# Will this change to a Trainium2 kernel pass its check?

The kernel runs 3 model parts in a row (qformer, siglip, santa) on the 8 cores of one Trainium2 chip. It is written with Tile and Bass and kept as a source tree under src/, which a build step joins into one file. The check builds it, runs it in the instruction-level simulator with the race detector on, and compares the outputs with a reference. The source before the change passes.

## The change

~~~diff
--- a/src/qformer/layer.py
+++ b/src/qformer/layer.py
@@ -131,7 +131,6 @@
         turned.append(third("dve"))
         marks.append(cross.mix(s, plan, CROSS_MIX, 2, turned[2]))
         mixed = selfattn.finish_mix(s, CROSS_MIX, marks, plan.cols_cross[:, 2:4], plan.mix2)
-        preload(s, kit.ACT.Gelu_apprx_tanh)
         s.keep(mixed, plan.mix2)
         s.banks([mixed[0]], 5)
         s.banks([mixed[1]], 6)
@@ -148,6 +147,7 @@
 def feed_forward(kit, plan, wires, stream, pack):
     consts, rows, sums, banks = kit.consts, (0, 1), (4, 7), (5, 6, 0, 1, 2, 3)
     with section(kit, "second_start") as s:
+        preload(s, kit.ACT.Gelu_apprx_tanh)
         warm(s, 2, 3)
         close.residual_turned(s, rows, plan.b_co, plan.x1T)
         warm(s, 2, 3)
@@ -177,7 +177,6 @@
         mlp.down(s, plan, 4, sums, hid[4])
         summed = mlp.down(s, plan, 5, sums, hid[5])
         out = mlp.finish(s, plan, sums, summed)
-        preload(s, kit.ACT.Exp)
         s.keep(out, plan.part)
         s.banks([out[0]], 4)
         s.banks([out[1]], 7)
@@ -191,6 +190,7 @@
 def hand_over(kit, plan, wires, stream):
     consts = kit.consts
     with section(kit, "fold") as s:
+        preload(s, kit.ACT.Exp)
         summed, rows = fold.rows(s, plan, (5, 6))
         gate = s.gate(summed[0])
         s.keep(summed[1:], plan.parts)
--- a/src/siglip/layer.py
+++ b/src/siglip/layer.py
@@ -17,7 +17,6 @@
         q_out, k_out, v_done, scored = attention.project(s, plan, arrived)
         turned, exps, mixed = attention.attend(s, plan, scored, v_done)
         evacuated, copied = attention.send_copies(s, plan, mixed)
-        preload(s, kit.ACT.Gelu_apprx_tanh)
         s.keep(copied, plan.mix_a, plan.mix_b)
         for n, bank in enumerate((1, 2, 5, 6)):
             s.banks([turned[n]], bank)
@@ -34,6 +33,7 @@
 def feed_forward(kit, plan, wires, stream, all_y0):
     rows, sums, banks = (5, 6, 7), (3, 4, 2), (6, 7, 0, 1, 5)
     with section(kit, "siglip_start") as s:
+        preload(s, kit.ACT.Gelu_apprx_tanh)
         picked = close.pick(s, plan, all_y0)
         warm(s, 2, 0)
         close.residual(s, plan, rows, picked, lambda: warm(s, 2, 0))
@@ -57,7 +57,6 @@
         for m in (c.HIDDEN_TILES - 2, c.HIDDEN_TILES - 1):
             summed = mlp.down(s, plan, m, sums, hid[m])
         out = mlp.finish(s, plan, sums, summed)
-        preload(s, kit.ACT.Exp)
         s.keep(out, plan.part)
         for mark, bank in zip(out, sums):
             s.banks([mark], bank)
@@ -68,6 +67,7 @@
     wires.post("parts3", [scatter(plan.parts[:, :], plan.part[:, :], "R (S r) n -> S (R r) n")])
 def hand_over(kit, plan, wires, stream, next_plan):
     with section(kit, "siglip_fold") as s:
+        preload(s, kit.ACT.Exp)
         turned = keys_ahead.turn_keys(s, next_plan, (0, 1), (6, 7))
         pace(s, 5, 0)
         summed, rows = fold.rows(s, plan, (3, 4, 2))
~~~

## Review

The change moves four activation-table preloads from one section to the start of a later one. Where is preload defined, and which lines of src call it?

~~~text
$ grep -rnE 'preload|ACT_TABLE|table' src
src/schedule.py:7:from src.common.matmul import preload
src/schedule.py:72:        preload(s, kit.ACT.Exp, [zeros])
src/common/matmul.py:32:def preload(s, func, after=()):
src/qformer/layer.py:2:from src.common.matmul import pace, preload, warm
src/qformer/layer.py:134:        preload(s, kit.ACT.Gelu_apprx_tanh)
src/qformer/layer.py:180:        preload(s, kit.ACT.Exp)
src/siglip/layer.py:2:from src.common.matmul import pace, preload, warm
src/siglip/layer.py:20:        preload(s, kit.ACT.Gelu_apprx_tanh)
src/siglip/layer.py:60:        preload(s, kit.ACT.Exp)
~~~

The grep showed the definition at src/common/matmul.py line 32 and five call sites, four of which are the moved ones. What does preload read and write, and on which engine does it act?

~~~text
$ cat -n src/common/matmul.py | sed -n '1,70p'
1	from concourse import mybir
2	ALU = mybir.AluOpType
3	ACT = mybir.ActivationFunctionType
4	def chain(s, out, pairs, after=(), start=True, stop=True, each=None):
5	    s.wait("pe", *after)
6	    last = len(pairs) - 1
7	    for i, (lhs_t, rhs) in enumerate(pairs):
8	        if each:
9	            s.wait("pe", each[i])
10	        ins = s.kit.pe.matmul(out, lhs_t, rhs, start=start and i == 0, stop=stop and i == last)
11	    return s.mark("pe", ins)
12	def flips(s, moves, after=(), base=0):
13	    s.wait("pe", *after)
14	    for out, in_ in moves:
15	        rows = slice(base, base + in_.shape[0])
16	        ins = s.kit.pe.transpose(out, in_, s.kit.consts.eye[rows, rows])
17	    return s.mark("pe", ins)
18	def columns(s, bank, pieces, out):
19	    kit = s.kit
20	    for col, first, row in pieces:
21	        spot = kit.f32(bank)[first : first + row.shape[1], col : col + 1]
22	        ins = kit.pe.matmul(spot, row, kit.consts.ones[:, 0:1], start=True, stop=True)
23	    made = s.mark("pe", ins)
24	    return copy(s, "dve", out[:, :], kit.f32(bank)[:, : out.shape[1]], [made])
25	def add_col(s, engine, out, in_, col, after=(), scale=None):
26	    if engine == "act":
27	        return s.op("act", after, s.kit.act.activation, out, in_, ACT.Identity, bias=col)
28	    call = s.engines[engine].tensor_scalar
29	    if scale is None:
30	        return s.op(engine, after, call, out, in_, col, None, ALU.add)
31	    return s.op(engine, after, call, out, in_, col, scale, ALU.add, ALU.mult)
32	def preload(s, func, after=()):
33	    consts = s.kit.consts
34	    mark = s.op("act", after, s.kit.act.activation, consts.spill[:, :], consts.zeros[:, 0:1], func)
35	    s.keep([mark], consts.spill, consts.zeros)
36	    return mark
37	def warm(s, n, bank):
38	    zeros = s.kit.consts.zeros
39	    for _ in range(n):
40	        ins = s.kit.pe.matmul(s.kit.f32(bank), zeros[:, :128], zeros[:, :], start=True, stop=True)
41	    mark = s.mark("pe", ins)
42	    s.keep([mark], zeros)
43	    return mark
44	PAUSE = 400
45	def pace(s, rounds, bank):
46	    kit, zeros = s.kit, s.kit.consts.zeros
47	    if s.count.get("pe"):
48	        s.wait("pe", ("pe", s.count["pe"]))
49	    kit.pe.nop(cycle_cnt=1)
50	    for k in range(rounds):
51	        ins = kit.pe.matmul(kit.f32(bank), zeros[:, :128], zeros[:, :], start=True, stop=True)
52	        if k < rounds - 1:
53	            kit.pe.nop(cycle_cnt=PAUSE)
54	    paced = s.mark("pe", ins)
55	    s.banks([paced], bank)
56	    s.keep([paced], zeros)
57	    return paced
58	def affine_col(s, engine, out, in_, gain, bias, after=()):
59	    if engine == "act":
60	        return s.op("act", after, s.kit.act.activation, out, in_, ACT.Identity, bias=bias, scale=gain)
61	    return s.op(engine, after, s.engines[engine].tensor_scalar, out, in_, gain, bias, ALU.mult, ALU.add)
62	def copy(s, engine, out, in_, after=(), scale=None):
63	    if scale is not None and engine != "act":
64	        return s.op(engine, after, s.engines[engine].tensor_scalar, out, in_, scale, None, ALU.mult)
65	    if engine == "act":
66	        return s.op("act", after, s.kit.act.activation, out, in_, ACT.Copy, scale=1.0 if scale is None else scale)
67	    return s.op(engine, after, s.engines[engine].tensor_copy, out, in_)
~~~

Lines 32 to 36 showed that preload runs an act activation from consts.zeros into consts.spill, counts a mark and registers it through s.keep. Where are section, keep, banks, mark and op defined, and where do spill and zeros live?

~~~text
$ grep -rnE 'def (section|keep|banks|mark|op|wait|gate|need|use)\b|class |spill|contextmanager' src
src/common/norm.py:6:class Stats:
src/common/norm.py:17:class View:
src/common/kit.py:4:class Kit:
src/common/arena.py:17:class Arena:
src/common/stream.py:2:class Stream:
src/common/order.py:1:from contextlib import contextmanager
src/common/order.py:5:class Lines:
src/common/order.py:12:class Section:
src/common/order.py:17:    def mark(self, line, ins, by=1):
src/common/order.py:22:    def wait(self, engine, *marks):
src/common/order.py:28:    def op(self, engine, after, call, *args, **kwargs):
src/common/order.py:31:    def gate(self, *marks):
src/common/order.py:37:    def keep(self, marks, *tensors):
src/common/order.py:46:    def banks(self, marks, *numbers):
src/common/order.py:48:@contextmanager
src/common/order.py:49:def section(kit, name):
src/common/consts.py:4:class Consts:
src/common/consts.py:19:                "spill": ([128, 1], F32),
src/common/consts.py:23:        self.eye32, self.fold32, self.zeros, self.spill = rest
src/common/vectors.py:3:class Pack:
src/common/matmul.py:34:    mark = s.op("act", after, s.kit.act.activation, consts.spill[:, :], consts.zeros[:, 0:1], func)
src/common/matmul.py:35:    s.keep([mark], consts.spill, consts.zeros)
src/common/exchange.py:6:class Exchange:
src/common/softmax.py:6:class Soft:
src/qformer/plan.py:5:class Plan:
src/santa/plan.py:4:class Plan:
src/build.py:43:class Module:
src/build.py:112:            self.edit(n.lineno, line.index(n.name.encode(), line.index(b"class " if isinstance(n, ast.ClassDef) else b"def ", n.col_offset) + 4), n.name, self.prefix + n.name)
src/siglip/plan.py:6:class Plan:
~~~

The class grep pointed to src/common/order.py for Section, mark, wait, op, gate, keep, banks and section. How does a section begin and end, and what do keep, rest and banks tell Tile about the guarded memory?

~~~text
$ cat -n src/common/order.py | sed -n '1,80p'
1	from contextlib import contextmanager
2	ENGINES = ("pe", "act", "dve", "pool")
3	RING = 8
4	VECTORS = 4
5	class Lines:
6	    def __init__(self, tc):
7	        names = [*ENGINES, *(f"load{k}" for k in range(RING)), *(f"vec{k}" for k in range(VECTORS))]
8	        self.semaphores = {name: tc.alloc_semaphore(name) for name in names}
9	        self.gate, self.opened = tc.alloc_semaphore("gate"), 0
10	def whole(tensor):
11	    return tensor[tuple(slice(None) for _ in tensor.shape)]
12	class Section:
13	    def __init__(self, kit, lines, done):
14	        self.kit, self.lines, self.done = kit, lines, done
15	        self.count, self.reached, self.first, self.fixed = {}, {}, None, {}
16	        self.engines = {"pe": kit.pe, "act": kit.act, "dve": kit.dve, "pool": kit.pool, "sp": kit.sp}
17	    def mark(self, line, ins, by=1):
18	        ins.then_inc(self.lines[line], by)
19	        self.count[line] = self.count.get(line, 0) + by
20	        self.first = self.first or (line, self.count[line])
21	        return line, self.count[line]
22	    def wait(self, engine, *marks):
23	        for mark in marks:
24	            line, n = mark
25	            if self.reached.get((engine, line), 0) < n:
26	                self.engines[engine].wait_ge(self.lines[line], n)
27	                self.reached[engine, line] = n
28	    def op(self, engine, after, call, *args, **kwargs):
29	        self.wait(engine, *after)
30	        return self.mark(engine, call(*args, **kwargs))
31	    def gate(self, *marks):
32	        self.wait("pool", *marks)
33	        lines = self.kit.lines
34	        self.kit.pool.nop().then_inc(lines.gate, 1)
35	        lines.opened += 1
36	        return lines.opened
37	    def keep(self, marks, *tensors):
38	        for t in tensors:
39	            if id(t) in self.kit.fixed:
40	                self.fixed[id(t)] = t
41	        for line, n in marks:
42	            more = [whole(t) for t in tensors if id(t) not in self.fixed]
43	            self.done.setdefault((self.lines[line], n), []).extend(more)
44	    def rest(self, *tensors):
45	        self.keep([*self.count.items()], *tensors)
46	    def banks(self, marks, *numbers):
47	        self.keep(marks, *(self.kit.arena.banks[k] for k in numbers))
48	@contextmanager
49	def section(kit, name):
50	    done = {}
51	    with kit.tc.tile_critical(name=name, done=done):
52	        s = Section(kit, kit.lines.semaphores, done)
53	        yield s
54	        s.rest()
55	        if s.fixed:
56	            line, n = s.first
57	            done.setdefault((s.lines[line], n), []).extend(whole(t) for t in s.fixed.values())
~~~

Lines 37 to 57 of src/common/order.py showed that tensors in kit.fixed are released at the section's first mark, which the moved preload now becomes. Line 39 tests membership in kit.fixed. Which tensors are put into fixed, and which lines of src use first, lines.semaphores or spill?

~~~text
$ grep -rnE 'fixed|\.first\b|semaphores|\.lines\b|\.spill|\.done\b|clear|tile_critical' src
src/schedule.py:73:        two.pack.clear(s)
src/schedule.py:78:    kit.fixed = {id(t) for t in kit.consts.read_only}
src/common/kit.py:13:        self.lines = Lines(tc)
src/common/kit.py:17:        self.fixed = set()
src/common/stream.py:9:                kit.sp.wait_ge(kit.lines.gate, gate)
src/common/order.py:8:        self.semaphores = {name: tc.alloc_semaphore(name) for name in names}
src/common/order.py:14:        self.kit, self.lines, self.done = kit, lines, done
src/common/order.py:15:        self.count, self.reached, self.first, self.fixed = {}, {}, None, {}
src/common/order.py:18:        ins.then_inc(self.lines[line], by)
src/common/order.py:20:        self.first = self.first or (line, self.count[line])
src/common/order.py:26:                self.engines[engine].wait_ge(self.lines[line], n)
src/common/order.py:33:        lines = self.kit.lines
src/common/order.py:39:            if id(t) in self.kit.fixed:
src/common/order.py:40:                self.fixed[id(t)] = t
src/common/order.py:42:            more = [whole(t) for t in tensors if id(t) not in self.fixed]
src/common/order.py:43:            self.done.setdefault((self.lines[line], n), []).extend(more)
src/common/order.py:51:    with kit.tc.tile_critical(name=name, done=done):
src/common/order.py:52:        s = Section(kit, kit.lines.semaphores, done)
src/common/order.py:55:        if s.fixed:
src/common/order.py:56:            line, n = s.first
src/common/order.py:57:            done.setdefault((s.lines[line], n), []).extend(whole(t) for t in s.fixed.values())
src/common/consts.py:23:        self.eye32, self.fold32, self.zeros, self.spill = rest
src/common/vectors.py:24:    def clear(self, s):
src/common/matmul.py:34:    mark = s.op("act", after, s.kit.act.activation, consts.spill[:, :], consts.zeros[:, 0:1], func)
src/common/matmul.py:35:    s.keep([mark], consts.spill, consts.zeros)
src/siglip/layer.py:43:        arrived = close.first(s, plan, 0)
~~~

The class grep pointed to src/common/consts.py, where line 19 gives spill a shape. Where do spill and zeros lie, who writes them first, and are they fixed?

~~~text
$ cat -n src/common/consts.py | sed -n '1,60p'
1	from concourse import mybir
2	from src.common.arena import BF16, F32
3	ALU = mybir.AluOpType
4	class Consts:
5	    def __init__(self, kit):
6	        square, row = ([128, 128], BF16), ([1, 512], BF16)
7	        at = kit.line_up(
8	            "const",
9	            {
10	                "eye": square,
11	                "eye4": square,
12	                "ones": row,
13	                "ones4": row,
14	                "fold": ([128, 32], BF16),
15	                "power": ([128, 1], F32),
16	                "eye32": ([128, 128], F32),
17	                "fold32": ([128, 32], F32),
18	                "zeros": ([128, 512], BF16),
19	                "spill": ([128, 1], F32),
20	            },
21	        )
22	        self.eye, self.eye4, self.ones, self.ones4, self.fold, self.power, *rest = at.values()
23	        self.eye32, self.fold32, self.zeros, self.spill = rest
24	        self.read_only = (self.eye, self.eye4, self.ones, self.ones4, self.fold, self.power, self.zeros)
25	        self.close = (self.ones, self.eye, self.power)
26	        self.quarter = (self.ones4, self.eye4)
27	    def fill(self, s):
28	        dve = s.kit.dve
29	        zeros = s.op("dve", (), dve.memset, self.zeros[:, :], 0.0)
30	        s.op("dve", (), dve.memset, self.ones[:, :], 1.0)
31	        s.op("dve", (), dve.memset, self.ones4[:, :], 0.25)
32	        rows = s.op("dve", (), dve.memset, self.power[:, :], -0.5)
33	        s.keep([zeros], self.zeros)
34	        s.keep([rows], self.power, self.ones, self.ones4)
35	        return zeros
36	    def build(self, s):
37	        kit = s.kit
38	        pool, dve, eye32, fold32 = kit.pool, kit.dve, self.eye32[:, :], self.fold32[:, :]
39	        zero = s.op("pool", (), pool.memset, eye32, 0.0)
40	        diagonal = s.op(
41	            "pool", [zero], pool.affine_select,
42	            out=eye32, in_=eye32, compare_op=ALU.not_equal, fill=1.0, base=0, pattern=[[-1, 128]], channel_multiplier=1,
43	        )
44	        eye = s.op("dve", [diagonal], dve.tensor_copy, self.eye[:, :], eye32)
45	        quarter = s.op("dve", (), dve.tensor_scalar, self.eye4[:, :], eye32, 0.25, None, ALU.mult)
46	        grouped = eye32.rearrange("p (g t r) -> p t r g", t=2, g=4)
47	        summed = fold32.rearrange("p (t r) -> p t r", t=2)
48	        sums = s.op("dve", (), dve.tensor_reduce, summed, grouped, mybir.AxisListType.X, ALU.add)
49	        fold = s.op("dve", [sums], dve.tensor_copy, self.fold[:, :], fold32)
50	        s.keep([eye], self.eye)
51	        s.keep([quarter], self.eye4)
52	        s.keep([fold], self.fold, self.fold32, self.eye32)
53	        s.keep([diagonal], self.eye32)
54	        return fold
~~~

Line 24 of src/common/consts.py lists zeros as read-only and line 78 of src/schedule.py makes that list fixed, so spill is not fixed. Line 72 of src/schedule.py holds the first preload. In what order are the sections opened, and what stands between the moved preloads' old and new places?

~~~text
$ cat -n src/schedule.py | sed -n '1,80p'
1	from concourse import mybir
2	from concourse.bass import ds
3	from src.common.arena import Arena
4	from src.common.consts import Consts
5	from src.common.exchange import Exchange
6	from src.common.kit import Kit
7	from src.common.matmul import preload
8	from src.common.order import section
9	from src.common.stream import Stream, small
10	from src.qformer import layer as qformer
11	from src.qformer.loads import early_vectors
12	from src.qformer.loads import late_vectors as qformer_vectors
13	from src.qformer.loads import source as qformer_source
14	from src.qformer.plan import Plan as QformerPlan
15	from src.santa import layer as santa
16	from src.santa.loads import late_vectors as santa_vectors
17	from src.santa.loads import source as santa_source
18	from src.santa.plan import Plan as SantaPlan
19	from src.santa.plan import constants as santa_constants
20	from src.siglip import layer as siglip
21	from src.siglip.loads import late_vectors as siglip_vectors
22	from src.siglip.loads import source as siglip_source
23	from src.siglip.plan import Plan as SiglipPlan
24	def run(tc, ins, outs):
25	    with tc.nc.sbuf_tensor("slab", [128, Arena.total()], mybir.dt.uint8):
26	        kit = Kit(tc, ins, outs, tc.nc.sbuf_base - Arena.total())
27	        kit.consts = Consts(kit)
28	        one = QformerPlan(kit)
29	        two = SiglipPlan(kit, one.end)
30	        three = SantaPlan(kit, two.end)
31	        loads = [*qformer_source(kit, one), *siglip_source(kit, two), *santa_source(kit, three)]
32	        vectors = [*qformer_vectors(kit, one, two.pack), *siglip_vectors(kit, two), *santa_vectors(kit, three)]
33	        stream = Stream(kit, between(loads, vectors, "w_co"))
34	        wires = Exchange(kit, one.posts())
35	        start(kit, one, two, three)
36	        stream.batch("w_o", flight=4)
37	        qformer.self_attention(kit, one, wires)
38	        qformer.source_keys(kit, one, wires, stream)
39	        qformer.first_close(kit, one, wires, stream)
40	        qformer.cross_start(kit, one, wires)
41	        qformer.cross_attention(kit, one, wires, stream)
42	        qformer.feed_forward(kit, one, wires, stream, two.pack)
43	        siglip.prepare(kit, two)
44	        qformer.hand_over(kit, one, wires, stream)
45	        wires.close()
46	        wires = Exchange(kit, two.posts(one))
47	        qformer.rows_out(kit, one, wires)
48	        siglip.attend(kit, two, wires, stream, one.all_xn0T)
49	        siglip.feed_forward(kit, two, wires, stream, one.all_y0)
50	        qformer.output(kit, one)
51	        siglip.hand_over(kit, two, wires, stream, three)
52	        wires.close()
53	        wires = Exchange(kit, three.posts(two))
54	        siglip.rows_out(kit, two, wires)
55	        santa.columns(kit, three, wires, two.all_xn3T)
56	        santa.attend(kit, three, wires)
57	        siglip.output(kit, two)
58	        santa.finish(kit, three, wires, two.x2_cols)
59	        wires.close()
60	        santa.output(kit, three)
61	def between(loads, vectors, name):
62	    at = [load[0] for load in loads].index(name) + 1
63	    return [*loads[:at], ("vec2", None, vectors), *loads[at:]]
64	def start(kit, one, two, three):
65	    with section(kit, "start") as s:
66	        zeros = kit.consts.fill(s)
67	        kit.read_half("dve")
68	        read = s.op("dve", (), kit.dve.memset, three.own32[:, ds(kit.half["dve"], 1)], 0.0)
69	        for line, loads in zip(("vec0", "vec3"), early_vectors(kit, one)):
70	            small(s, line, "act", loads)
71	        built = kit.consts.build(s)
72	        preload(s, kit.ACT.Exp, [zeros])
73	        two.pack.clear(s)
74	        blank = s.op("pool", [built], kit.pool.memset, three.all_y2[:, :, :], 0.0)
75	        s.keep([blank], three.all_y2)
76	        s.wait("pool", read)
77	        santa_constants(s, three)
78	    kit.fixed = {id(t) for t in kit.consts.read_only}
~~~

The removed preload mark used to raise the act count of four sections. Which lines of src read the count dictionary or issue act instructions directly, possibly without a mark?

~~~text
$ grep -rnE 'count\[|\.count|kit\.act\.|, act\.|\bact = |"act", [0-9n]|engines\[' src
src/common/norm.py:36:        return s.op("act", after, kit.act.activation, out, in_, ACT.Identity, bias=stats.nm, scale=stats.rs)
src/common/norm.py:37:    call = s.engines[engine].tensor_scalar
src/common/stream.py:28:                s.keep([(line, s.count[line])], *unique(tensors))
src/common/stream.py:33:        mark = s.mark(line, s.engines[queue].dma_start(dst, src), 16)
src/common/order.py:15:        self.count, self.reached, self.first, self.fixed = {}, {}, None, {}
src/common/order.py:19:        self.count[line] = self.count.get(line, 0) + by
src/common/order.py:20:        self.first = self.first or (line, self.count[line])
src/common/order.py:21:        return line, self.count[line]
src/common/order.py:26:                self.engines[engine].wait_ge(self.lines[line], n)
src/common/order.py:45:        self.keep([*self.count.items()], *tensors)
src/common/matmul.py:27:        return s.op("act", after, s.kit.act.activation, out, in_, ACT.Identity, bias=col)
src/common/matmul.py:28:    call = s.engines[engine].tensor_scalar
src/common/matmul.py:34:    mark = s.op("act", after, s.kit.act.activation, consts.spill[:, :], consts.zeros[:, 0:1], func)
src/common/matmul.py:47:    if s.count.get("pe"):
src/common/matmul.py:48:        s.wait("pe", ("pe", s.count["pe"]))
src/common/matmul.py:60:        return s.op("act", after, s.kit.act.activation, out, in_, ACT.Identity, bias=bias, scale=gain)
src/common/matmul.py:61:    return s.op(engine, after, s.engines[engine].tensor_scalar, out, in_, gain, bias, ALU.mult, ALU.add)
src/common/matmul.py:64:        return s.op(engine, after, s.engines[engine].tensor_scalar, out, in_, scale, None, ALU.mult)
src/common/matmul.py:66:        return s.op("act", after, s.kit.act.activation, out, in_, ACT.Copy, scale=1.0 if scale is None else scale)
src/common/matmul.py:67:    return s.op(engine, after, s.engines[engine].tensor_copy, out, in_)
src/common/exchange.py:44:    return bin(route["dma_engine_mask"]).count("1")
src/common/softmax.py:18:    call = s.kit.act.activation
src/common/softmax.py:23:    return s.op(engine, after, s.engines[engine].tensor_scalar, p, p, soft.rc[rows, col : col + 1], None, ALU.mult)
src/qformer/selfattn.py:66:        turned.append((engines[h], plan.pT[:, 2 * h : 2 * h + 2, :].rearrange("p k n -> p (k n)"), tiles, [flipped]))
src/qformer/cross.py:38:        marks.append(s.op("act", top, kit.act.activation, p, half, kit.ACT.Exp, **how))
src/qformer/mlp.py:13:    return s.op("act", [done], s.kit.act.activation, plan.hid[:, m, :], out, ACT.Gelu_apprx_tanh, bias=pack.col("b_up", m))
src/siglip/mlp.py:14:    return s.op("act", [done], s.kit.act.activation, plan.hid[:n, m, :], out, ACT.Gelu_apprx_tanh, bias=bias)
~~~

The count grep found no hard-coded act count. The grep of act instructions listed helper calls, but some choose the engine by name. Which lines of src name the engine act?

~~~text
$ grep -rnE '"act"' src
src/schedule.py:70:            small(s, line, "act", loads)
src/common/norm.py:35:    if engine == "act":
src/common/norm.py:36:        return s.op("act", after, kit.act.activation, out, in_, ACT.Identity, bias=stats.nm, scale=stats.rs)
src/common/arena.py:6:    "act": 21760,
src/common/order.py:2:ENGINES = ("pe", "act", "dve", "pool")
src/common/order.py:16:        self.engines = {"pe": kit.pe, "act": kit.act, "dve": kit.dve, "pool": kit.pool, "sp": kit.sp}
src/common/matmul.py:26:    if engine == "act":
src/common/matmul.py:27:        return s.op("act", after, s.kit.act.activation, out, in_, ACT.Identity, bias=col)
src/common/matmul.py:34:    mark = s.op("act", after, s.kit.act.activation, consts.spill[:, :], consts.zeros[:, 0:1], func)
src/common/matmul.py:59:    if engine == "act":
src/common/matmul.py:60:        return s.op("act", after, s.kit.act.activation, out, in_, ACT.Identity, bias=bias, scale=gain)
src/common/matmul.py:63:    if scale is not None and engine != "act":
src/common/matmul.py:65:    if engine == "act":
src/common/matmul.py:66:        return s.op("act", after, s.kit.act.activation, out, in_, ACT.Copy, scale=1.0 if scale is None else scale)
src/common/softmax.py:19:    return s.op("act", after, call, p, scores, ACT.Exp, bias=soft.nb[rows, cols], scale=scale, accum_out=soft.sm[rows, cols])
src/qformer/selfattn.py:31:    k_a_out = add_col(s, "act", plan.k_a[:, :], k_a, plan.cols_self[:, 2:3], [k_a_done])
src/qformer/selfattn.py:32:    k_b_out = add_col(s, "act", plan.k_b[:, :], k_b, plan.cols_self[LOW, 3:4], [k_b_done])
src/qformer/selfattn.py:54:    v_out = copy(s, "act", plan.v[:, 1, :], v_1[0], [v_1[1]])
src/qformer/selfattn.py:58:    banks, engines, turned = (4, 0, 5), ("dve", "dve", "act"), []
src/qformer/selfattn.py:85:        add_col(s, "act", out[:, 128:192], second, bias[:, 1:2], [marks[2]]),
src/qformer/cross.py:38:        marks.append(s.op("act", top, kit.act.activation, p, half, kit.ACT.Exp, **how))
src/qformer/layer.py:13:        for engine in ("act", "dve"):
src/qformer/layer.py:19:        evacs = [source.turn(s, plan, 0, 2, "act")]
src/qformer/layer.py:29:            source.turn(s, plan, 2, 4, "act"),
src/qformer/layer.py:31:            source.turn_rest(s, plan, 2, 5, "act"),
src/qformer/layer.py:98:        evacs = [source.values(s, plan, 0, 0, "act"), source.values(s, plan, 2, 1, "dve")]
src/qformer/layer.py:123:        turned = [first("act")]
src/qformer/source.py:25:    k_out = lambda: add_col(s, "act", plan.ck_b[:, 0, :], out[LOW, :], plan.cols_source[LOW, 1:2], [done])
src/qformer/source.py:30:    return copy(s, "act", plan.cv[:, 0:4, 128:192], spots, [flipped])
src/qformer/mlp.py:13:    return s.op("act", [done], s.kit.act.activation, plan.hid[:, m, :], out, ACT.Gelu_apprx_tanh, bias=pack.col("b_up", m))
src/qformer/mlp.py:19:    return rows.evacuate(s, ("dve", "act"), banks, plan.part, summed)
src/qformer/close.py:45:        normalize(s, "act", stats, plan.xn[:, CHUNKS[1]], chunks[1], [shifted]),
src/qformer/close.py:50:    for i, engine in enumerate(("dve", "act")):
src/qformer/plan.py:10:            "act",
src/qformer/plan.py:30:        self.cp, self.cpT = lay("act", wide, at=3 * c.DIM * 2).values()
src/qformer/plan.py:60:        self.rows, self.wide = lay("act", {"rows0": ([32, c.DIM], F32), "wide0": bf(32, c.NEXT)}, at=12288).values()
src/santa/layer.py:14:        keys = attention.keep_keys(s, plan, turned, "act")
src/santa/project.py:13:        engine = ("dve", "act", "dve", "act", "dve", "pool", "dve", "act")[t % 8]
src/santa/plan.py:12:            **lay("act", {"t_kT": bf(128, c.BLOCK, c.KEYS), "t_w_o": bf(128, c.TILES, c.COLS)}),
src/santa/attention.py:24:    row = copy(s, "act", plan.k_row[:, :].rearrange("p (R n) -> p R n", R=8), part(0))
(55 lines in all)
~~~

In src/qformer/layer.py the first deleted mark followed finish_mix. Do its act instructions carry their own marks, which layer.py line 135 then keeps?

~~~text
$ cat -n src/qformer/selfattn.py | sed -n '50,95p'
50	def soften(s, plan, scores, v_1):
51	    soft, p = plan.soft, plan.p
52	    tops = [peak(s, soft, slice(h, h + 1), scores[h][0], [scores[h][1]]) for h in range(3)]
53	    exps = [expo(s, soft, h, p[:, h, :], scores[h][0], [tops[h]]) for h in range(3)]
54	    v_out = copy(s, "act", plan.v[:, 1, :], v_1[0], [v_1[1]])
55	    return exps, v_out
56	def mix(s, plan, exps, v_marks, fill):
57	    kit, soft, p = s.kit, plan.soft, plan.p
58	    banks, engines, turned = (4, 0, 5), ("dve", "dve", "act"), []
59	    for h in range(3):
60	        done = inverse(s, soft, slice(h, h + 1), [exps[h]])
61	        shared = share(s, "dve", soft, h, p[:, h, :], [done])
62	        tiles = kit.bf16(banks[h])[:, 0:256]
63	        moves = [(tiles[:, kt * 128 : (kt + 1) * 128], p[:, h, kt * 128 : (kt + 1) * 128]) for kt in range(2)]
64	        flipped = flips(s, moves, [shared])
65	        fill(h)
66	        turned.append((engines[h], plan.pT[:, 2 * h : 2 * h + 2, :].rearrange("p k n -> p (k n)"), tiles, [flipped]))
67	        if h:
68	            turned[h - 1] = copy(s, *turned[h - 1])
69	    turned[2] = copy(s, *turned[2])
70	    marks = [mix_head(s, MIX, plan.v, plan.pT, 2, h, [turned[h], *v_marks]) for h in range(3)]
71	    return marks, turned, finish_mix(s, MIX, marks, plan.cols_self[:, 4:6], plan.mix1)
72	MIX = (6, 1)
73	def mix_head(s, banks, v, p_turned, tiles, h, after):
74	    low, high = slice(0, 64), slice(64, 128)
75	    first, second = s.kit.f32(banks[0]), s.kit.f32(banks[1])
76	    whole = [(first[(low, high)[h], 0:128], slice(0, 128))] if h < 2 else [(second[low, 0:64], low), (second[high, 0:64], high)]
77	    s.wait("pe", *after)
78	    for spot, positions in whole:
79	        done = chain(s, spot, [(v[:, t, h * 64 : (h + 1) * 64], p_turned[:, tiles * h + t, positions]) for t in range(tiles)])
80	    return done
81	def finish_mix(s, banks, marks, bias, out):
82	    first, second = s.kit.f32(banks[0])[:, 0:128], s.kit.f32(banks[1])[:, 0:64]
83	    return (
84	        add_col(s, "dve", out[:, 0:128], first, bias[:, 0:1], [marks[1]]),
85	        add_col(s, "act", out[:, 128:192], second, bias[:, 1:2], [marks[2]]),
86	    )
~~~

In src/siglip/layer.py the first deleted mark followed send_copies. Do that function and attend mark every act instruction?

~~~text
$ cat -n src/siglip/attention.py | sed -n '1,80p'
1	from src.common.matmul import add_col, affine_col, chain, copy, flips, warm
2	from src.common.softmax import expo, inverse, peak, share
3	from src.siglip import config as c
4	DIMS = slice(0, c.HEAD)
5	UNITS = [(h, i) for h in range(c.HEADS) for i in range(2)]
6	def arrive(s, plan, received):
7	    grouped = received[:, :, :].rearrange("p R (k t r) -> p k t R r", k=c.TILES, t=2)
8	    marks = []
9	    for t in range(c.TILES):
10	        out = plan.hT[:, t, :].rearrange("p (t R r) -> p t R r", t=2, r=16)
11	        cols = plan.norm_a[:, 0, t : t + 1], plan.norm_a[:, 1, t : t + 1]
12	        marks.append(affine_col(s, ("dve", "act")[t % 2], out, grouped[:, t, :, :, :], *cols))
13	    return marks
14	def project(s, plan, arrived):
15	    kit, pack = s.kit, plan.pack
16	    head = lambda h: slice(h * c.HEAD, (h + 1) * c.HEAD)
17	    pairs = lambda w, h: [(w[:, t, head(h)], plan.hT[:, t, :]) for t in range(c.TILES)]
18	    q, k, v = kit.f32(1)[DIMS, :], [kit.f32(b)[DIMS, 0:256] for b in (2, 4)], kit.f32(3)
19	    for h in range(c.HEADS):
20	        q_done = chain(s, q[:, h * 256 : (h + 1) * 256], pairs(plan.w_q, h), each=None if h else arrived)
21	    for h in range(c.HEADS):
22	        at = q[:, h * 256 : (h + 1) * 256]
23	        q_out = add_col(s, "dve", plan.q[:, h, :], at, pack.col("b_q", h, DIMS), [q_done], c.SCALE)
24	    k_out = []
25	    for h, engine in enumerate(("act", "dve")):
26	        done = chain(s, k[h], pairs(plan.w_k, h))
27	        k_out.append(add_col(s, engine, plan.k[:, h, :], k[h], pack.col("b_k", h, DIMS), [done]))
28	    rows = lambda i: [(plan.hT[:, t, i * 128 : (i + 1) * 128], plan.w_v[:, t, :]) for t in range(c.TILES)]
29	    chain(s, v[:, 0 : c.COLS], rows(0))
30	    scored = score(s, plan, q_out, k_out)
31	    v_done = chain(s, v[:, c.COLS : 2 * c.COLS], rows(1))
32	    return q_out, k_out, v_done, scored
33	def score(s, plan, q_out, k_out):
34	    units = []
35	    for (h, i), bank in zip(UNITS, (5, 6, 7, 0)):
36	        out, q = s.kit.f32(bank)[:, 0:256], plan.q[:, h, i * 128 : (i + 1) * 128]
37	        units.append((out, chain(s, out, [(q, plan.k[:, h, :])], [q_out, k_out[h]])))
38	    return units
39	def attend(s, plan, scored, v_done):
40	    kit, soft, p = s.kit, plan.soft, plan.p
41	    pad = s.op("pool", (), kit.pool.memset, plan.v[:, :, c.HEAD : 2 * c.HEAD], 0.0)
42	    tops = [peak(s, soft, slice(n, n + 1), out, [mark]) for n, (out, mark) in enumerate(scored)]
43	    exps = [expo(s, soft, n, p[:, n, :], out, [tops[n]]) for n, (out, _) in enumerate(scored)]
44	    heads = plan.v[:, :, :].rearrange("p i (g d) -> p i g d", g=3)[:, :, 0::2, :]
45	    v_out = copy(s, "act", heads, kit.f32(3)[:, : 2 * c.COLS].rearrange("p (i h d) -> p i h d", i=2, h=2), [v_done])
46	    turned, wide, thin = [], kit.f32(4)[:, 0:256], kit.f32(3)[: c.THIN, 0:256]
47	    pairs = lambda h, cols: [(plan.v[:, kt, cols], plan.pT[:, h, kt, :]) for kt in range(2)]
48	    for n, (h, i) in enumerate(UNITS):
49	        done = inverse(s, soft, slice(n, n + 1), [exps[n]])
50	        shared = share(s, "dve", soft, n, p[:, n, :], [done])
51	        tiles = kit.bf16((1, 2, 5, 6)[n])[:, 0:256].rearrange("p (k n) -> p k n", k=2)
52	        if n != 2:
53	            warm(s, 1 if n else 2, (1, 2, 5, 6)[n])
54	        flipped = flips(s, [(tiles[:, kt, :], p[:, n, kt * 128 : (kt + 1) * 128]) for kt in range(2)], [shared])
55	        if n == 3:
56	            s.wait("pe", pad, v_out)
57	            chain(s, wide, pairs(0, slice(0, 128)), turned[0:2], stop=False)
58	        turned.append(copy(s, "act" if n % 2 else "dve", plan.pT[:, h, :, i * 128 : (i + 1) * 128], tiles, [flipped]))
59	    chain(s, wide, pairs(1, slice(c.HEAD, c.HEAD + 128)), turned[2:4], start=False)
60	    mixed = chain(s, thin, pairs(1, slice(c.HEAD + 128, 3 * c.HEAD)))
61	    return turned, exps, mixed
62	def send_copies(s, plan, mixed):
63	    kit, pack, rows = s.kit, plan.pack, slice(0, c.THIN)
64	    pair = lambda t, n: t[:n, 0:2, :].rearrange("p i n -> p (i n)")
65	    a = add_col(s, "dve", pair(plan.mix_a, 128), kit.f32(4)[:, 0:256], pack.col("b_v", 0), [mixed])
66	    b = add_col(s, "act", pair(plan.mix_b, c.THIN), kit.f32(3)[rows, 0:256], pack.col("b_v", 1, rows), [mixed])
67	    marks = []
68	    for tensor, first, n in ((plan.mix_a, a, 128), (plan.mix_b, b, c.THIN)):
69	        rest = tensor[:, 2:8, :].rearrange("p (c i) n -> p c (i n)", i=2)
70	        marks.append(copy(s, "dve", rest, pair(tensor, n).unsqueeze(1).to_broadcast([n, 3, 256]), [first]))
71	    return (a, b), marks
~~~

The grep for the act name pointed to src/qformer/mlp.py line 19, where rows.evacuate takes dve and act. Do evacuate and its neighbours in src/common/rows.py return a mark of each engine, with no preload needed behind them?

~~~text
$ cat -n src/common/rows.py | sed -n '1,60p'
1	from src.common.matmul import chain, copy
2	CHUNK = 384
3	def cuts(n):
4	    return [slice(i * CHUNK, (i + 1) * CHUNK) for i in range(n)]
5	def region(kit, bank, rows=128):
6	    return kit.f32(bank)[:rows, :CHUNK]
7	def start(s, banks, ones, bias):
8	    for bank, at in zip(banks, cuts(len(banks))):
9	        mark = chain(s, region(s.kit, bank), [(ones[:, :128], bias[:, at])], stop=False)
10	    return mark
11	def add(s, banks, eye, x, after=(), cols=None):
12	    for bank, at in zip(banks, cols or cuts(len(banks))):
13	        mark = chain(s, region(s.kit, bank), [(eye[:, :], x[:, at])], after, start=False, stop=False)
14	    return mark
15	def fold(s, banks, parts):
16	    kit, chunks = s.kit, cuts(len(banks))
17	    return [chain(s, region(kit, bank, 32), [(kit.consts.fold[:, :], parts[:, at])]) for bank, at in zip(banks, chunks)]
18	def evacuate(s, engines, banks, out, after, rows=128):
19	    chunks = zip(engines, banks, cuts(len(banks)), after)
20	    return [copy(s, engine, out[:, at], region(s.kit, bank, rows), [mark]) for engine, bank, at, mark in chunks]
~~~

Lines 81 to 86 of selfattn.py, 62 to 71 of siglip/attention.py and 18 to 20 of rows.py showed each act instruction passing through op, so none lacked a mark. The body of the siglip fold was not read. Does the check pass?

## Verdict

1. The change moves four act preloads, each reading zeros[:, 0:1] and writing spill (src/common/matmul.py 32-36), from one section to a later section's start.
2. Lost cover: the old mark was the last act mark, and rest takes the current count (order.py 45). Each listed act activation goes through op, which marks it, and finish_mix, send_copies and evacuate return their own marks. No released tensor loses cover.
3. Spill: preload is its only writer in the grep, and it is kept under the preload's mark. The next preload comes in a later section, where Tile orders the access; each new section in the diff has one preload.
4. Early release: fixed tensors are released at the first mark (order.py 55-57), now act 1. The printed writes to these constants are in fill and build, called in start before kit.fixed is set, so no later write can pass readers.
5. Counts: the closing rest adds the act key, and the grep shows no fixed act count.
6. Blocking: the earlier spill access is itself a preload, already ahead on act.
7. Open but light: the siglip fold was not read. The deadlock risk weighs most and comes out closed by step 6.

Forecast: passes.

## The check

~~~text
tile_stack_qformer_siglip_santa.py: 40 modules, 1880 lines
Relative error of output 0 in the simulator: 4.841e-03
Relative error of output 1 in the simulator: 5.892e-03
Relative error of output 2 in the simulator: 6.663e-03
1 passed
~~~

## What the pass rests on

The check passed, with the three relative errors below 0.007. With the Gelu preload gone, the act add_col of finish_mix likely holds the last act mark of cross_attention, and its tensor is kept at one line. Which lines of src name mix2, and does another key also hold it?

~~~text
$ grep -rnE 'mix2|def mix\b' src
src/qformer/selfattn.py:56:def mix(s, plan, exps, v_marks, fill):
src/qformer/cross.py:52:def mix(s, plan, banks, h, turned):
src/qformer/layer.py:133:        mixed = selfattn.finish_mix(s, CROSS_MIX, marks, plan.cols_cross[:, 2:4], plan.mix2)
src/qformer/layer.py:134:        s.keep(mixed, plan.mix2)
src/qformer/layer.py:146:    wires.post("mix2", [gather(plan.all2[:, :, :], plan.mix2[:, :], ROWS)])
src/qformer/plan.py:70:                "mix2": bf(128, c.COLS),
src/qformer/plan.py:88:            "mix2": [self.all2[:, :, :]],
~~~

The keep of mix2 in cross_attention names both marks of finish_mix. Which lines of the changed src/qformer/layer.py stand between finish_mix and the mix2 post, and does any other line there tie the post to act?

~~~text
$ cat -n src/qformer/layer.py | sed -n '126,152p'
126	        turned.append(second("dve"))
127	        warm(s, 4, 4)
128	        marks = [cross.mix(s, plan, CROSS_MIX, h, turned[h]) for h in range(2)]
129	        third = cross.turn(s, plan, 2, 4, cross.spread(s, plan, 2, exps[1]))
130	        warm(s, 1, 7)
131	        turned.append(third("dve"))
132	        marks.append(cross.mix(s, plan, CROSS_MIX, 2, turned[2]))
133	        mixed = selfattn.finish_mix(s, CROSS_MIX, marks, plan.cols_cross[:, 2:4], plan.mix2)
134	        s.keep(mixed, plan.mix2)
135	        s.banks([mixed[0]], 5)
136	        s.banks([mixed[1]], 6)
137	        s.banks([exps[1][1], marks[2]], 0, 1, 7)
138	        s.banks([turned[0]], 2)
139	        s.banks([turned[1]], 3)
140	        s.banks([turned[2]], 4)
141	        s.keep([scored[1]], plan.cq_b, plan.ck_b)
142	        s.keep([marks[2]], plan.cv, plan.cpT)
143	        s.rest(plan.cp, plan.cols_cross)
144	        s.rest(*plan.soft.tensors, kit.consts.eye)
145	    stream.batch("w_down", gate)
146	    wires.post("mix2", [gather(plan.all2[:, :, :], plan.mix2[:, :], ROWS)])
147	def feed_forward(kit, plan, wires, stream, pack):
148	    consts, rows, sums, banks = kit.consts, (0, 1), (4, 7), (5, 6, 0, 1, 2, 3)
149	    with section(kit, "second_start") as s:
150	        preload(s, kit.ACT.Gelu_apprx_tanh)
151	        warm(s, 2, 3)
152	        close.residual_turned(s, rows, plan.b_co, plan.x1T)
~~~

The grep showed mix2 kept at layer.py line 134 alone and read by the post at line 146; lines 135 to 145 add no other key for it. With the preload gone behind finish_mix, is the mark of the act add_col in that keep what orders the post behind columns 128 to 191 of mix2?

The removed preload was the trailing act instruction of cross_attention; now the mark of the act add_col in finish_mix, mixed[1], is the last act mark there. Line 134 of src/qformer/layer.py lists mix2 under it beside the dve mark. That listing lets the gather at line 146 wait until act has written columns 128 to 191. With the dve mark alone, the section declares mix2 finished while the act write, which waits for the third head's matmuls, may be outstanding, so the send reads mix2 with nothing ordering it behind act.

~~~diff
--- a/src/qformer/layer.py
+++ b/src/qformer/layer.py
@@ -131,7 +131,7 @@
         turned.append(third("dve"))
         marks.append(cross.mix(s, plan, CROSS_MIX, 2, turned[2]))
         mixed = selfattn.finish_mix(s, CROSS_MIX, marks, plan.cols_cross[:, 2:4], plan.mix2)
-        s.keep(mixed, plan.mix2)
+        s.keep(mixed[:1], plan.mix2)
         s.banks([mixed[0]], 5)
         s.banks([mixed[1]], 6)
         s.banks([exps[1][1], marks[2]], 0, 1, 7)
~~~

Data race: the build likely accepts the patch, and the race detector likely raises RaceCondition on mix2 between the act activation that writes columns 128 to 191 and the remote DMA of the mix2 post.

~~~text
tile_stack_qformer_siglip_santa.py: 40 modules, 1880 lines
Relative error of output 0 in the simulator: 4.841e-03
Relative error of output 1 in the simulator: 5.892e-03
Relative error of output 2 in the simulator: 6.663e-03
1 passed
~~~

The answer is no: without the act mark in that keep the check still passed, with the same relative errors, so that listing did not decide the result; whether and by what the post was ordered otherwise was not shown. Does the moved preload's own act increment, on which the new section's listed count stands, decide it?

In siglip_start the moved preload is the first act instruction. Its increment makes act 1 true, the value under which spill is listed and the fixed constants are released (src/common/order.py lines 55 to 57). The patch keeps the activation and that count but takes away the increment. The body then adds one less than the largest listed act value. By the docs on critical sections, Tile refuses a build in which it is able to establish that a body falls short of the largest listed value; a later act wait would otherwise be short by one for ever.

~~~diff
--- a/src/siglip/layer.py
+++ b/src/siglip/layer.py
@@ -33,7 +33,10 @@
 def feed_forward(kit, plan, wires, stream, all_y0):
     rows, sums, banks = (5, 6, 7), (3, 4, 2), (6, 7, 0, 1, 5)
     with section(kit, "siglip_start") as s:
-        preload(s, kit.ACT.Gelu_apprx_tanh)
+        kit.act.activation(kit.consts.spill[:, :], kit.consts.zeros[:, 0:1], kit.ACT.Gelu_apprx_tanh)
+        s.count["act"] = 1
+        s.first = ("act", 1)
+        s.keep([s.first], kit.consts.spill)
         picked = close.pick(s, plan, all_y0)
         warm(s, 2, 0)
         close.residual(s, plan, rows, picked, lambda: warm(s, 2, 0))
~~~

Refused: the build likely stops at the section siglip_start with a message that its body does not add the listed value 1 of the semaphore act, before any core runs.

~~~text
tile_stack_qformer_siglip_santa.py: 40 modules, 1883 lines
E   concourse.bass_interp.DeadlockException: Deadlock detected!
Core 1 deadlocked waiting for Sem103 (dve), sem=134 is_ge 135 in I-7253
Core 1 deadlocked waiting for Sem101 (pe), sem=168 is_ge 169 in I-7243
Core 1 deadlocked waiting for Sem102 (act), sem=53 is_ge 54 in I-7234
Core 1 deadlocked waiting for Sem103 (dve), sem=134 is_ge 139 in I-2072
Core 1 deadlocked waiting for Sem117 (gate), sem=8 is_ge 9 in I-7308
(cores stuck: [0, 1, 2, 3, 4, 5, 6, 7]; every core's waits and its program are in check.log)
1 failed
~~~

## Why

Each moved preload remains one act activation issued through op, so its increment of the semaphore act and the section's count rise together (src/common/order.py lines 17 to 30), and spill is kept under that mark (src/common/matmul.py lines 34 and 35). The second try bears out the count: with the increment gone in siglip_start but the count kept, core 1 waited for act 54 at 53, and all 8 cores were stuck. The runs do not isolate the ordering of spill or the early release of the fixed constants.

The first try slipped in holding that, without the act mark under mix2, nothing orders the send behind act: the check still passed, with the same relative errors.

In these runs, preloads whose increments matched their counts passed in both positions, while one counted without its increment deadlocked.

Read before the verdict: src/common/matmul.py:1-70, src/common/order.py:1-80, src/common/consts.py:1-60, src/schedule.py:1-80, src/qformer/selfattn.py:50-95, src/siglip/attention.py:1-80, src/common/rows.py:1-60.
